# Will this change to a Trainium2 kernel pass its check?

The kernel runs 3 model parts in a row (nemotron, olmoe, olmo) on the 8 cores of one Trainium2 chip. It is written with Tile and Bass and kept as a source tree under src/, which a build step joins into one file. The check builds it, runs it in the instruction-level simulator with the race detector on, and compares the outputs with a reference. The source before the change passes.

## The change

~~~diff
--- a/src/common/stages.py
+++ b/src/common/stages.py
@@ -8,6 +8,7 @@
     "e.attend",
     "e.rows",
     "e.share",
+    "e.late",
     "e.overflow",
     "e.gather",
     "e.expand",
--- a/src/nemotron/down.py
+++ b/src/nemotron/down.py
@@ -56,6 +56,7 @@
         move_out(L, k, by_columns(L.part_right)[:, k], ps[:], L.rstd_rows[:, 0:1])
     scatter_rows(L, L.parts_right[:], L.part_right[:])
 def send_below(L):
+    below(L, (2,))
     flat = lambda tile: tile[:].rearrange("p q c -> p (q c)")
     L.xchg.scatter(flat(L.parts_below), flat(L.part_below), "R (h S a) f -> S (R h a) f", sizes={"h": 2})
 
--- a/src/nemotron/finish.py
+++ b/src/nemotron/finish.py
@@ -62,6 +62,9 @@
         open_sums(nc, [ps], lambda _: [(dense(L.sel_below[h]), x2[:, at(h, q)]) for h in range(2)])
         add_parts(L, ps, dense(rowsel), L.parts_below, L.parts_below[:, q])
         move_out(L, q, below[:, q], ps[:], L.c_own[0:TR, 2:3])
+    L.rest = right, below
+def send_rest(L):
+    right, below = L.rest
     pieces = [(lambda r: L.right[TR * r : TR * (r + 1), :], right[:])]
     for h in range(2):
         rows, first = slice(LATE * h, LATE * (h + 1)), lambda r: L.below[LATE * r : LATE * (r + 1), :]
--- a/src/nemotron/plan.py
+++ b/src/nemotron/plan.py
@@ -14,11 +14,11 @@
     "tail": Span(SIDE + 24 * KIB, 8 * KIB, "n.project", "n.finish"),
     "part": Span(MID + 54 * KIB, 9216, "n.down", "n.finish"),
     "recv": Span(R3, 4096, "n.down", "n.finish"),
-    "recv_late": Span(R2 + 6144, 5120, "n.down", "e.share"),
-    "x2_rows": Span(R2, 6144, "n.project", "e.share"),
+    "recv_late": Span(R2 + 6144, 5120, "n.down", "e.late"),
+    "x2_rows": Span(R2, 6144, "n.project", "e.late"),
     "x_rows": Span(MID + 8 * KIB, 4096, "n.finish", "n.finish"),
-    "late_rows": Span(SIDE, 5120, "e.share", "e.share"),
-    "keep": Span(R1, 4096, "n.start", "e.share"),
+    "late_rows": Span(R3 + 4096, 5120, "e.late", "e.finish"),
+    "keep": Span(R1, 4096, "n.start", "e.late"),
 }
 BANKS = {
     "warm": 7, "warm_x": 6, "warm_mix": 2, "warm_x2": 6,
--- a/src/olmoe/attend.py
+++ b/src/olmoe/attend.py
@@ -7,13 +7,13 @@
 from src.olmoe.config import D, DC, HD, HL, KT, NEG, SCORE_SCALE, T
 from src.olmoe.loads import load_rest
 def make_room(L):
-    L.st_every = L.sb.shared.tile([N_CORES, 2 * T], F32, "st_every")
+    L.st_every = L.sb.make.tile([N_CORES, 2 * T], F32, "st_every")
     return (L.st_every,)
 def start(L):
     load_rest(L)
     transpose_x(L)
     input_rms(L)
-def attend(L):
+def attend(L, meanwhile):
     L.ps_qk, L.ps_v = L.ps("qk", [T, 2, DC]), L.ps("v", [T, DC])
     L.st = L.sb.work.tile([T, 2], F32, "st")
     project(L, L.ps_qk[:, 0], "w_q")
@@ -22,12 +22,11 @@
     row_sum(L, 1)
     rotation_tables(L)
     send_row_sums(L)
-    L.xchg.settle("sum")
     rotate(L)
     project(L, L.ps_v[:], "w_v")
     value_rows(L)
     raw_scores(L)
-    keep_warm(L, 8)
+    meanwhile()
     norm_factors(L)
     keep_warm(L, 8)
     mix(L)
--- a/src/olmoe/finish.py
+++ b/src/olmoe/finish.py
@@ -7,7 +7,7 @@
     L.full = [[L.sb.full.tile([T, DT], BF16, f"full{t}{m}") for m in range(TEAM)] for t in range(2)]
     halves = [t for team in L.full for t in team]
     for t in halves:
-        L.nc.gpsimd.memset(t[:], 0.0)
+        L.nc.vector.memset(t[:], 0.0)
     return L.hid_all, *halves
 def finish(L, x_next):
     L.xchg.hand_on(x_next, slice(0, NEXT_T), L.y[0:NEXT_T, :].unsqueeze(1))
--- a/src/olmoe/plan.py
+++ b/src/olmoe/plan.py
@@ -12,7 +12,8 @@
     "work": Span(MID + 32 * KIB, 20 * KIB, "e.attend", "e.rows"),
     "part": Span(SIDE + 10 * KIB, 4096, "e.rows", "e.rows"),
     "x2_rows": Span(SIDE + 14 * KIB, 4096, "e.share", "e.share"),
-    "shared": Span(R3, 9216, "e.attend", "e.gather"),
+    "x2": Span(R3, 4096, "e.attend", "e.gather"),
+    "parts": Span(R3 + 4096, 4096, "e.attend", "e.share"),
     "hid_all": Span(SIDE + 8 * KIB, 4 * KIB, "e.gather", "e.down"),
     "full": Span(SIDE + 12 * KIB, 8 * KIB, "e.gather", "o.start"),
     "junk": Span(R4, 4096, "e.gather", "e.gather"),
--- a/src/olmoe/rows.py
+++ b/src/olmoe/rows.py
@@ -7,12 +7,13 @@
 from src.olmoe.routing import assign_slots, count_tokens, slots_on_partitions, spread_gates
 TRANSFERS = 2
 def make_room(L):
-    L.parts = L.sb.shared.tile([128, D], BF16, "parts")
-    L.x2 = L.sb.shared.tile([T, D], BF16, "x2")
+    L.parts = L.sb.parts.tile([128, D], BF16, "parts")
+    L.x2 = L.sb.x2.tile([T, D], BF16, "x2")
     return L.parts, L.x2
 def rows(L):
     L.stream.load("e_gate_1", half_loads(L, 1, "w_gate"))
     send_partial_rows(L)
+    L.xchg.settle("sum")
     spread_gates(L)
     spread_expert_gain(L)
     assign_slots(L)
--- a/src/schedule.py
+++ b/src/schedule.py
@@ -30,6 +30,7 @@
 from src.olmoe.overflow import overflow
 from src.olmoe.plan import BANKS as E_BANKS
 from src.olmoe.rows import TRANSFERS, make_room, rows, share
+WARM_X = 14
 WARM_X2 = 10
 WARM_K = 5
 def run(p):
@@ -57,7 +58,8 @@
     e_prepare.finish_constants(e)
     n_finish.fill_selectors(n)
     e.x = e.sb.x.tile([NEXT_T, NEXT_D], BF16, "e_x")
-    with n.xchg.block("sum", (*n_down.make_room(n), e.x), n_down.TRANSFERS, own_sends=True):
+    room = (*n_down.make_room(n), e.x, *e_attend.make_room(e))
+    with n.xchg.block("sum", room, n_down.TRANSFERS + 1, own_sends=True):
         n_down.send_next(n)
         n_finish.own_centers(n, e.ownsel)
         enter("n.finish")
@@ -67,29 +69,27 @@
         e_loads.load_ahead(e, n.xchg.sent(e.x))
         e_prepare.spread_input_gain(e)
         n_down.right(n)
+        keep_warm(e, WARM_X)
         enter("e.attend")
         e_attend.start(e)
-        n_down.below(n, (2,))
-        n_down.send_below(n)
+        e_attend.attend(e, lambda: n_down.send_below(n))
 def olmoe(enter, n, e, o):
-    enter("e.attend")
-    with e.xchg.block("row_sums", e_attend.make_room(e), 1, own_sends=True):
-        e_attend.attend(e)
     n_finish.store_next(n, e.x)
     enter("e.rows")
-    with e.xchg.block("rows", (*make_room(e), *n_finish.make_late_room(n)), TRANSFERS + n_finish.TRANSFERS, own_sends=True):
+    with e.xchg.block("rows", make_room(e), TRANSFERS, own_sends=True):
         rows(e)
         enter("e.share")
         share(e)
+        enter("e.late")
         n_finish.sum_rest(n, e.rowsel)
-        e.xchg.settle("row_sums")
         e.xchg.settle("rows")
     enter("e.overflow")
     overflow(e)
     keep_warm(e, WARM_X2)
     enter("e.gather")
     o.x_halves = o.sb.x_halves.tile([B, 2 * D], BF16, "x_halves")
-    with e.xchg.block("hidden", (*e_finish.make_room(e), o.x_halves), e_finish.TRANSFERS, own_sends=True):
+    room = (*e_finish.make_room(e), o.x_halves, *n_finish.make_late_room(n))
+    with e.xchg.block("hidden", room, e_finish.TRANSFERS + n_finish.TRANSFERS, own_sends=True):
         e_gather(e)
         enter("e.expand")
         e_expand(e)
@@ -101,6 +101,7 @@
         enter("e.finish")
         o_loads.load_values(o)
         e_finish.finish(e, o.x_halves)
+        n_finish.send_rest(n)
         e.xchg.settle("hidden")
         early_keys(o)
 def olmo(enter, n, e, o, p):
~~~

## Review

The change moves the late rows of the first layer to the hidden block, merges two exchange blocks and moves several tiles. Which files does src/ hold, so that the placement, exchange and stage code can be located?

~~~text
$ wc -l src/*
     1 src/NAME
   206 src/build.py
    15 src/common/activations.py
    76 src/common/arena.py
    20 src/common/base.py
    61 src/common/collect.py
    46 src/common/constants.py
    60 src/common/exchange.py
    41 src/common/layer.py
    32 src/common/norms.py
    42 src/common/order.py
    58 src/common/pe.py
    29 src/common/routes.py
    10 src/common/softmax.py
    22 src/common/stages.py
    54 src/common/stream.py
    20 src/common/token_rows.py
    17 src/main.py
   157 src/nemotron/attend.py
    22 src/nemotron/config.py
    60 src/nemotron/down.py
    77 src/nemotron/finish.py
    14 src/nemotron/gathered.py
    62 src/nemotron/loads.py
   121 src/nemotron/norm1.py
    46 src/nemotron/norm2.py
    30 src/nemotron/plan.py
    60 src/nemotron/project.py
    71 src/nemotron/qkv.py
    53 src/nemotron/start.py
    56 src/nemotron/up.py
    41 src/olmo/config.py
    71 src/olmo/finish.py
    53 src/olmo/loads.py
    66 src/olmo/mlp.py
    26 src/olmo/plan.py
    58 src/olmo/prepare.py
    60 src/olmo/project.py
    68 src/olmo/qkv.py
    35 src/olmo/scores.py
    59 src/olmo/values.py
   120 src/olmoe/attend.py
    30 src/olmoe/config.py
    60 src/olmoe/down.py
    80 src/olmoe/experts.py
    23 src/olmoe/finish.py
    31 src/olmoe/loads.py
    54 src/olmoe/overflow.py
    38 src/olmoe/plan.py
    52 src/olmoe/prepare.py
    59 src/olmoe/routing.py
    41 src/olmoe/rows.py
   127 src/schedule.py
  2891 total
~~~

The listing gives src/common/arena.py as a likely owner of memory. How does src/common/arena.py turn Span entries into memory, and what does it check about stages and overlap?

~~~text
$ cat -n src/common/arena.py | sed -n '1,76p'
1	from collections import Counter
2	from contextlib import contextmanager
3	from itertools import combinations
4	from types import SimpleNamespace
5	from typing import NamedTuple
6	from src.common.base import BF16, F32, KIB, bytes_of
7	from src.common.stages import STAGES
8	SBUF_BYTES = 212832
9	BANK_BYTES = 2 * KIB
10	LOW = 0
11	MID = 64 * KIB
12	SIDE = 128 * KIB
13	R0 = 160 * KIB
14	R1 = R0 + 2560
15	R2 = R1 + 4096
16	R3 = R2 + 12288
17	R4 = R3 + 9216
18	R5 = R4 + 9216
19	R6 = R5 + 5632
20	class Span(NamedTuple):
21	    at: int
22	    size: int
23	    first: str
24	    last: str
25	    def holds(self, stage):
26	        return STAGES.index(self.first) <= STAGES.index(stage) <= STAGES.index(self.last)
27	    def meets(self, other):
28	        bytes_meet = self.at < other.at + other.size and other.at < self.at + self.size
29	        return bytes_meet and (self.holds(other.first) or other.holds(self.first))
30	class Area:
31	    def __init__(self, arena, name, span):
32	        self.arena, self.name, self.span, self.next = arena, name, span, 0
33	    def tile(self, shape, dtype, name, at=None):
34	        start = self.next if at is None else at
35	        end = start + bytes_of(shape, dtype)
36	        self.next = max(self.next, end)
37	        assert end <= self.span.size, f"{self.name}: {name} ends {end - self.span.size} bytes too late"
38	        assert self.span.holds(self.arena.now), f"{self.name} is not there in {self.arena.now}"
39	        return self.arena.sbuf.tile(shape, dtype, name=name, offset=self.span.at + start)
40	    def slots(self, n, shape, dtype, name):
41	        for turn in range(1 << 30):
42	            yield self.tile(shape, dtype, name, at=turn % n * bytes_of(shape, dtype))
43	class Banks:
44	    def __init__(self, arena, plan):
45	        self.arena, self.plan, self.turns = arena, plan, Counter()
46	        for name in plan:
47	            assert isinstance(plan[name], int) or self._ring(name), f"{name} has no banks"
48	    def _ring(self, name):
49	        while isinstance(self.plan[name], str):
50	            name = self.plan[name]
51	        return name
52	    def __call__(self, name, shape=None, dtype=F32):
53	        ring = self._ring(name)
54	        bank = self.plan[ring]
55	        if not isinstance(bank, int):
56	            bank = bank[self.turns[ring] % len(bank)]
57	            self.turns[ring] += 1
58	        shape = shape or [128, BANK_BYTES // (2 if dtype == BF16 else 4)]
59	        return self.arena.psum.tile(shape, dtype, name=f"ps_{name}", offset=BANK_BYTES * bank)
60	class Arena:
61	    def __init__(self, sbuf, psum, plans):
62	        self.sbuf, self.psum, self.plans, self.now = sbuf, psum, plans, STAGES[0]
63	        spans = {f"{layer}.{name}": span for layer, plan in plans.items() for name, span in plan.items()}
64	        for name, span in spans.items():
65	            assert span.at % 32 == 0 and span.at + span.size <= SBUF_BYTES, f"{name} is outside SBUF"
66	        for (a, one), (b, other) in combinations(spans.items(), 2):
67	            assert not one.meets(other), f"{a} and {b} share bytes in one stage"
68	    def enter(self, stage):
69	        assert STAGES.index(stage) >= STAGES.index(self.now), f"{stage} comes before {self.now}"
70	        self.now = stage
71	    def areas(self, layer):
72	        return SimpleNamespace(**{k: Area(self, f"{layer}.{k}", span) for k, span in self.plans[layer].items()})
73	@contextmanager
74	def open_arena(tc, plans):
75	    with tc.tile_pool(name="sbuf", bufs=1) as sbuf, tc.psum_pool(name="psum", bufs=1) as psum:
76	        yield Arena(sbuf, psum, plans)
~~~

arena.py asserts that spans meeting in a stage do not share bytes, and the order of stages decides which spans meet. Which spans does src/nemotron/plan.py hold before the change?

~~~text
$ cat -n src/nemotron/plan.py | sed -n '1,30p'
1	from src.common.arena import LOW, MID, R1, R2, R3, SIDE, Span
2	from src.common.base import KIB
3	AREAS = {
4	    "w_up": Span(LOW, 54 * KIB, "n.start", "n.up"),
5	    "w_qkv": Span(SIDE, 30 * KIB, "n.start", "n.attend"),
6	    "w_o": Span(R3, 18 * KIB, "n.start", "n.project"),
7	    "w_down": Span(MID, 54 * KIB, "n.up", "n.down"),
8	    "x": Span(R2, 12 * KIB, "n.start", "n.attend"),
9	    "u": Span(LOW + 54 * KIB, 9984, "n.attend", "n.attend"),
10	    "work": Span(MID, 54 * KIB, "n.start", "n.project"),
11	    "mix_all": Span(MID + 54 * KIB, 9216, "n.attend", "n.project"),
12	    "x2_all": Span(LOW + 54 * KIB, 9216, "n.project", "n.up"),
13	    "norm2": Span(SIDE, 16 * KIB, "n.project", "n.up"),
14	    "tail": Span(SIDE + 24 * KIB, 8 * KIB, "n.project", "n.finish"),
15	    "part": Span(MID + 54 * KIB, 9216, "n.down", "n.finish"),
16	    "recv": Span(R3, 4096, "n.down", "n.finish"),
17	    "recv_late": Span(R2 + 6144, 5120, "n.down", "e.share"),
18	    "x2_rows": Span(R2, 6144, "n.project", "e.share"),
19	    "x_rows": Span(MID + 8 * KIB, 4096, "n.finish", "n.finish"),
20	    "late_rows": Span(SIDE, 5120, "e.share", "e.share"),
21	    "keep": Span(R1, 4096, "n.start", "e.share"),
22	}
23	BANKS = {
24	    "warm": 7, "warm_x": 6, "warm_mix": 2, "warm_x2": 6,
25	    "c_row": 6, "xT": (0, 1, 2, 3, 4, 5, 6), "b_a": 7, "tabs": 3, "rstd": 3, "rep": (0, 4),
26	    "kk": 7, "z": (5, 6, 4), "zv": 2, "kr": 2, "vp": 3, "gt": (1, 7, 3, 3),
27	    "s": (1, 0, 7), "pT": (1, 0, 7), "o": (5, 6, 3), "cb": 4,
28	    "gb2": 3, "x2": (3, 4, 6), "sums": 5, "x2_rows": (7, 0), "tot": 7,
29	    "up": (0, 1, 2, 5, 6), "down": (3, 4, 7, 6, 0, 1, 2, 5, 7), "c_own": 4, "sum": (4, 7, 6, 0), "late_sum": (5, 6, 7),
30	}
~~~

The call of n_down.below moves into send_below. What do below and send_below do in src/nemotron/down.py, and how many transfers belong to the block sum?

~~~text
$ cat -n src/nemotron/down.py | sed -n '1,60p'
1	from src.common.base import ACT, BF16
2	from src.common.norms import times
3	from src.common.token_rows import by_columns, scatter_rows
4	from src.nemotron.config import FF_T, NEXT_D, NEXT_T, T
5	from src.nemotron.loads import load_fourth
6	TRANSFERS = 4
7	def make_room(L):
8	    L.parts = L.sb.recv.tile([NEXT_T, NEXT_D], BF16, "n_parts")
9	    L.parts_right = L.sb.recv_late.tile([NEXT_T, 1024], BF16, "parts_right")
10	    L.parts_below = L.sb.recv_late.tile([NEXT_T, 3, 512], BF16, "parts_below")
11	    return L.parts, L.parts_right, L.parts_below
12	def below_columns(h, q):
13	    return 1024 * h + 512 * q if q < 2 else NEXT_D + 512 * h
14	def tile_of(L, i, column):
15	    w, at = (L.w["w_down", 0], column) if column < NEXT_D else (L.w["w_down", 1], column - NEXT_D)
16	    return w[i][:, at : at + 512]
17	def move_out(L, k, out, ps, scale):
18	    if k % 2:
19	        L.nc.scalar.activation(out=out, in_=ps, func=ACT.Copy, scale=scale)
20	    else:
21	        times(L.nc, out, ps, scale)
22	def products(L, banks, columns, tiles):
23	    for i in tiles:
24	        for ps, column in zip(banks, columns):
25	            L.nc.tensor.matmul(
26	                ps[:], lhsT=L.hid[i][:, 0:NEXT_T], rhs=tile_of(L, i, column), start=i == 0, stop=i == FF_T - 1
27	            )
28	def products_below(L, banks, qs):
29	    for i in range(FF_T):
30	        for ps, q in zip(banks, qs):
31	            for h in range(2):
32	                L.nc.tensor.matmul(
33	                    ps[64 * h : 64 * (h + 1), :], lhsT=L.hid[i][:, NEXT_T:T], rhs=tile_of(L, i, below_columns(h, q)),
34	                    start=i == 0, stop=i == FF_T - 1,
35	                )
36	def send_next(L):
37	    part, columns = L.sb.part.tile([NEXT_T, NEXT_D], BF16, "part_next"), range(0, NEXT_D, 512)
38	    banks = [L.ps("down") for _ in columns]
39	    products(L, banks, columns, range(FF_T))
40	    for k, ps in enumerate(banks):
41	        move_out(L, k, by_columns(part)[:, k], ps[:], L.rstd_rows[:, 0:1])
42	    scatter_rows(L, L.parts[:], part[:])
43	    load_fourth(L, L.xchg.sent(L.parts))
44	    L.part_below = L.sb.part.tile([NEXT_T, 3, 512], BF16, "part_below")
45	    L.part_right = L.sb.part.tile([NEXT_T, 1024], BF16, "part_right")
46	def below(L, qs):
47	    banks = [L.ps("down") for _ in qs]
48	    products_below(L, banks, qs)
49	    for q, ps in zip(qs, banks):
50	        move_out(L, q, L.part_below[:, q], ps[:], L.rstd_rows[:, 1:2])
51	def right(L):
52	    columns = (NEXT_D, NEXT_D + 512)
53	    banks = [L.ps("down") for _ in columns]
54	    products(L, banks, columns, range(FF_T))
55	    for k, ps in enumerate(banks):
56	        move_out(L, k, by_columns(L.part_right)[:, k], ps[:], L.rstd_rows[:, 0:1])
57	    scatter_rows(L, L.parts_right[:], L.part_right[:])
58	def send_below(L):
59	    flat = lambda tile: tile[:].rearrange("p q c -> p (q c)")
60	    L.xchg.scatter(flat(L.parts_below), flat(L.part_below), "R (h S a) f -> S (R h a) f", sizes={"h": 2})
~~~

The attention now runs inside the block sum. What does src/olmoe/attend.py send, wait for and read, and on which engines?

~~~text
$ cat -n src/olmoe/attend.py | sed -n '1,80p'
1	from src.common.base import ACT, ALU, BF16, F32, N_CORES, bcast_lead
2	from src.common.norms import inverse_rms, inverse_sqrt, share_sums, square_sum, times, totals_along, totals_down
3	from src.common.pe import (
4	    accumulate, by_dve, in_banks, keep_warm, row_to_all, spread_rows, times_gain, transposed,
5	)
6	from src.common.softmax import exp_rows, normalize_rows
7	from src.olmoe.config import D, DC, HD, HL, KT, NEG, SCORE_SCALE, T
8	from src.olmoe.loads import load_rest
9	def make_room(L):
10	    L.st_every = L.sb.shared.tile([N_CORES, 2 * T], F32, "st_every")
11	    return (L.st_every,)
12	def start(L):
13	    load_rest(L)
14	    transpose_x(L)
15	    input_rms(L)
16	def attend(L):
17	    L.ps_qk, L.ps_v = L.ps("qk", [T, 2, DC]), L.ps("v", [T, DC])
18	    L.st = L.sb.work.tile([T, 2], F32, "st")
19	    project(L, L.ps_qk[:, 0], "w_q")
20	    row_sum(L, 0)
21	    project(L, L.ps_qk[:, 1], "w_k")
22	    row_sum(L, 1)
23	    rotation_tables(L)
24	    send_row_sums(L)
25	    L.xchg.settle("sum")
26	    rotate(L)
27	    project(L, L.ps_v[:], "w_v")
28	    value_rows(L)
29	    raw_scores(L)
30	    keep_warm(L, 8)
31	    norm_factors(L)
32	    keep_warm(L, 8)
33	    mix(L)
34	def transpose_x(L):
35	    L.xT = L.sb.x_work.tile([128, KT, T], BF16, "xT")
36	    columns = transposed(L, [L.x[:, k::KT] for k in range(KT)])
37	    in_banks(L, "xT", L.xT[:], 4, columns, BF16, times_gain(L, L.ga, 4))
38	def input_rms(L):
39	    L.rstd = L.sb.const.tile([T, 1], F32, "e_rstd")
40	    inverse_rms(L.nc, L.rstd[:], L.x[:], L.sb.x_work.tile([T, D], BF16, "sq_junk")[:], L.eps)
41	def project(L, out, name):
42	    accumulate(L.nc, out, zip((L.xT[:, i] for i in range(KT)), L.w[name]))
43	def rotation_tables(L):
44	    nc, work = L.nc, L.sb.work
45	    ps_g = L.ps("g", [T, 2 * DC])
46	    row_to_all(nc, ps_g[:], L.gqk_row[:].rearrange("o i c -> o (i c)"), L.c.ones[0:1])
47	    ps_r = L.ps("r", [T, 2, HD // 2])
48	    for i, name in enumerate(("cos", "sin")):
49	        spread_rows(nc, ps_r[:, i], L.rows[name][:].rearrange("a (j f) -> a j f", j=8), L.spread)
50	    cs = work.tile([T, 2, HD // 2], F32, "cs")
51	    nc.vector.tensor_copy(out=cs[:], in_=ps_r[:])
52	    shape = [T, 4 * HL, HD // 2]
53	    L.gc, L.gs = (work.tile(shape, F32, name) for name in ("gc", "gs"))
54	    g = ps_g[:].rearrange("p (n e) -> p n e", n=4 * HL)
55	    for out, i in ((L.gc, 0), (L.gs, 1)):
56	        nc.vector.tensor_tensor(out=out[:], in0=g, in1=bcast_lead(cs[:, i], 4 * HL), op=ALU.mult)
57	def row_sum(L, i):
58	    junk = L.sb.work.tile([T, DC], F32, f"st_junk{i}")
59	    square_sum(L.nc, L.st[:, i : i + 1], L.ps_qk[:, i], junk[:], scale=L.rstd[:])
60	def send_row_sums(L):
61	    ps = L.ps("st", [1, 2, T])
62	    for i in range(2):
63	        L.nc.tensor.matmul(ps[:, i], lhsT=L.st[:, i : i + 1], rhs=L.c.ident_f[:], start=True, stop=True)
64	    share_sums(L, L.st_every, ps[:].rearrange("o i t -> o (i t)"), L.sb.make, L.nc.scalar.copy)
65	def rotate(L):
66	    nc, work = L.nc, L.sb.work
67	    src = L.ps_qk[:].rearrange("p i c -> p (i c)")
68	    a, b = (work.tile([T, 2 * HL, 2, HD // 2], F32, f"rot_{n}") for n in "ab")
69	    for out, t in ((a, L.gc), (b, L.gs)):
70	        nc.vector.scalar_tensor_tensor(
71	            out=out[:].rearrange("p i w e -> p (i w e)"), in0=src, scalar=L.rstd[:],
72	            in1=t[:].rearrange("p n e -> p (n e)"), op0=ALU.mult, op1=ALU.mult,
73	        )
74	    L.qk = work.tile([T, 2 * HL, 2, HD // 2], BF16, "qk")
75	    nc.vector.tensor_tensor(out=L.qk[:, :, 0], in0=a[:, :, 0], in1=b[:, :, 1], op=ALU.subtract)
76	    nc.vector.tensor_tensor(out=L.qk[:, :, 1], in0=a[:, :, 1], in1=b[:, :, 0], op=ALU.add)
77	def value_rows(L):
78	    L.v = L.sb.work.tile([T, HL, HD], BF16, "e_v")
79	    L.nc.scalar.activation(
80	        out=L.v[:].rearrange("p h e -> p (h e)"), in_=L.ps_v[:], func=ACT.Copy, scale=L.rstd[:]
~~~

Those files show the hazard: products_below with q 2 now runs after work tiles of e.attend such as gc and qk. Where do the w_down tiles lie in src/nemotron/loads.py?

~~~text
$ cat -n src/nemotron/loads.py | sed -n '1,62p'
1	from src.common.base import BF16, F32, N_CORES
2	from src.common.stream import Load, cut
3	from src.nemotron.config import D, FF_T, HEADS, KT, NEXT_D, ROT, T, TH, TQ, XB, XC
4	def by_partition(w):
5	    return w.rearrange("(b p c) f -> p b c f", b=XB, p=128)
6	def load_inputs(L, make_identities, ones_under):
7	    nc, ins, work = L.nc, L.ins, L.sb.work
8	    L.g1 = work.tile([128, KT], BF16, "g1")
9	    g_a = ins["g_a"][:].rearrange("(b p c) -> p b c", b=XB, p=128)
10	    L.stream.small("n_gain", [Load(L.g1, g_a, L.g1[:].rearrange("p (b c) -> p b c", b=XB))])
11	    L.x = [L.sb.x.tile([TH + 1, 2, D // XB], BF16, f"x{b}") for b in range(XB)]
12	    L.b_row = work.tile([128, D // XB], BF16, "b_row")
13	    nc.vector.memset(L.b_row[:].bitcast(F32), 0.0)
14	    make_identities(L)
15	    ones = [ones_under(L, 0, nc.vector), ones_under(L, 1, nc.gpsimd)]
16	    x = ins["x"].rearrange("(a p) (b f) -> b p a f", p=TH, b=XB)
17	    for b in range(XB):
18	        L.stream.single(Load(L.x[b], x[b], L.x[b][0:TH]), ones)
19	    L.trig = work.tile([2 * TQ, T // TQ, ROT], BF16, "trig")
20	    loads = [Load(L.b_row, ins["b_a"][:].rearrange("(b f) -> b f", b=XB), L.b_row[0:XB])]
21	    for i, name in enumerate(("cos", "sin")):
22	        loads.append(Load(L.trig, ins[name].rearrange("(q s) f -> q s f", q=TQ), L.trig[i * TQ : (i + 1) * TQ]))
23	    L.stream.small("n_vectors", loads)
24	def k_q_v(L):
25	    loads = []
26	    for name, n in (("w_k", XC), ("w_q", 4), ("w_v", XC)):
27	        for b in range(XB):
28	            some, slices = cut(L.sb.w_qkv, f"{name}{b}", by_partition(L.ins[name])[:, b], [n] * (XC // n))
29	            loads += some
30	            L.w.setdefault(name, []).extend(slices)
31	    return loads
32	def out_proj(L):
33	    wo = L.ins["w_o"].rearrange("(r h p) f -> h p r f", r=N_CORES, h=HEADS)
34	    loads, L.w["w_o"] = zip(*(cut(L.sb.w_o, f"wo{h}", wo[h], [N_CORES]) for h in range(HEADS)))
35	    return sum(loads, [])
36	def norm2_gains(L):
37	    names = ("g_m", "b_m")
38	    L.gb2_rows = [L.sb.work.tile([KT, 128], BF16, f"{name}_rows") for name in names]
39	    return [Load(t, L.ins[name][:].rearrange("(k p) -> k p", p=128)) for t, name in zip(L.gb2_rows, names)]
40	def up_proj(L, n, lo, hi):
41	    wu = L.ins["w_up"].rearrange("(r n p) f -> n p r f", r=N_CORES, n=3)
42	    loads, slices = cut(L.sb.w_up, f"wu{n}_{lo}", wu[n][:, lo:hi], [hi - lo])
43	    L.w["w_up"] |= {(n, r): one for r, one in zip(range(lo, hi), slices)}
44	    return loads
45	def down_proj(L, g):
46	    wd = L.ins["w_down"].rearrange("(i p) f -> p i f", p=128)
47	    columns, tiles = (slice(NEXT_D, D), [3, 3, 3]) if g else (slice(0, NEXT_D), [3, 3, 2, 1])
48	    loads, L.w["w_down", g] = cut(L.sb.w_down, f"wd{g}", wd[:, :, columns], tiles)
49	    return loads
50	def load_first(L):
51	    L.w = {"w_up": {}}
52	    L.stream.load("n_first", k_q_v(L) + out_proj(L) + up_proj(L, 0, 0, 2) + up_proj(L, 0, 2, 4))
53	    L.stream.load("n_gains", norm2_gains(L))
54	def load_second(L):
55	    L.stream.load("n_second", up_proj(L, 0, 4, 6) + up_proj(L, 0, 6, 7), L.xchg.sent(L.mix_all[1].tile))
56	def load_third(L, behind):
57	    cuts = [(0, 7, 8)] + [(n, r, r + 2) for n in (1, 2) for r in range(0, N_CORES, 2)]
58	    loads = sum([up_proj(L, *one) for one in cuts] + [down_proj(L, g) for g in range(2)], [])
59	    L.stream.load("n_third", loads[:-2], behind)
60	    L.last_loads = loads[-2:]
61	def load_fourth(L, behind):
62	    L.stream.load("n_fourth", L.last_loads, behind)
~~~

The w_down tiles g 1 end the span that work now overlies before products_below reads them. What sizes do T, DC, HL, HD, FF_T and NEXT_D have?

~~~text
$ grep -rnE '^(T|D|DC|HL|HD|KT|FF_T|NEXT_D|NEXT_T|XC|CAP|TH)\b|^[A-Z_, ]+ = ' src
src/nemotron/norm1.py:5:ON_ACT = (1, 4, 7, 9, 11)
src/nemotron/norm1.py:6:N_DVE = 4
src/nemotron/down.py:6:TRANSFERS = 4
src/nemotron/config.py:2:T = 192
src/nemotron/config.py:3:D = 3072
src/nemotron/config.py:4:ROT = 32
src/nemotron/config.py:5:HEADS = 3
src/nemotron/config.py:6:FF = 9216
src/nemotron/config.py:7:KT = D // 128
src/nemotron/config.py:8:NO = 3
src/nemotron/config.py:9:FF_T = FF // N_CORES // 128
src/nemotron/config.py:10:EPS = 1e-5
src/nemotron/config.py:11:SCORE_SCALE = 0.088388348
src/nemotron/config.py:12:MASKED = -(2.0**100)
src/nemotron/config.py:13:TH = 96
src/nemotron/config.py:14:TP = T + 128 - TH
src/nemotron/config.py:15:C_COLS = 128
src/nemotron/config.py:16:XB = 2
src/nemotron/config.py:17:XC = KT // XB
src/nemotron/config.py:18:TQ = 24
src/nemotron/config.py:19:NEXT_T, NEXT_D = 128, 2048
src/nemotron/plan.py:3:AREAS = {
src/nemotron/plan.py:23:BANKS = {
src/nemotron/up.py:7:LATE_UP = 2
src/nemotron/finish.py:8:LATE = (T - NEXT_T) // N_CORES
src/nemotron/finish.py:9:TRANSFERS = 2
src/nemotron/attend.py:14:LATE_V = 6
src/nemotron/attend.py:47:        L = self.L
src/nemotron/qkv.py:4:LATE = 4
src/schedule.py:34:WARM_K = 5
src/common/token_rows.py:3:TR = 16
src/common/token_rows.py:4:STEP = 7
src/common/token_rows.py:5:SPREAD = TR * STEP
src/common/stages.py:1:STAGES = (
src/common/base.py:4:ALU = mybir.AluOpType
src/common/base.py:5:ACT = mybir.ActivationFunctionType
src/common/base.py:6:AXIS = mybir.AxisListType
src/common/base.py:7:ENG = mybir.EngineType
src/common/base.py:8:N_CORES = 8
src/common/base.py:9:GROUPS = [list(range(N_CORES))]
(123 lines in all)
~~~

The sizes are asked of all the config files in src, while the library decides the outcome of a read after a tile has been replaced. Which pages and lines of docs describe a tile with an offset whose memory is taken by a later tile?

~~~text
$ grep -rnE 'offset=|released|use after|stale|overlap|deadlock' docs
(library or docs, not printed)
~~~

The docs grep pointed to line 29 of docs/trainium-docs/programming-models/02-tile.md and its section on tile offsets. What do the lines of that page say about reading a tile after another tile took its bytes?

~~~text
$ grep -rnE '[Oo]ffset|earlier tile|same bytes|refuse|raises|deadlock|program order' docs/trainium-docs/programming-models/02-tile.md
(library or docs, not printed)
~~~

The config grep showed the nemotron values but was cut before the olmoe ones. Which DC, HL, HD and T does src/olmoe/config.py set, so that the end of gc in work can be added up?

~~~text
$ cat -n src/olmoe/config.py | sed -n '1,30p'
1	from src.common.base import EVERY, N_CORES
2	T = 128
3	D = 2048
4	DC = D // N_CORES
5	HL = 2
6	HD = 128
7	X = 32
8	XC = X // N_CORES
9	TEAM = 4
10	XT = XC * TEAM
11	DT = D // TEAM
12	F = 512
13	CAP = 32
14	KT = D // 128
15	EPS = 1e-05
16	SCORE_SCALE = 0.088388348
17	NEG = -1.0e30
18	NEXT_T = 48
19	def input_shard_spec():
20	    return {
21	        "w_q": (None, EVERY),
22	        "w_k": (None, EVERY),
23	        "w_v": (None, EVERY),
24	        "w_o": (EVERY, None),
25	        "g_qn": (EVERY,),
26	        "g_kn": (EVERY,),
27	        "w_gate": (EVERY, None, None),
28	        "w_up": (EVERY, None, None),
29	        "w_down": ("core_a", None, ("core_b", "hbm")),
30	    }
~~~

The page says a tile's first write waits for the last use of tiles written earlier on its bytes. DC 256 and HL 2 put gc over wd1_0. Does src fix the scheduler's order, and which engines does src/main.py hold in program order?

~~~text
$ cat -n src/main.py | sed -n '1,17p'
1	from src.common.base import ENG
2	from src.common.layer import Program, open_program
3	from src.nemotron.config import input_shard_spec as nemotron_spec
4	from src.nemotron.plan import AREAS as NEMOTRON
5	from src.olmo.config import input_shard_spec as olmo_spec
6	from src.olmo.plan import AREAS as OLMO
7	from src.olmoe.config import input_shard_spec as olmoe_spec
8	from src.olmoe.plan import AREAS as OLMOE
9	from src.schedule import run
10	def input_shard_spec():
11	    specs = {"nemotron": nemotron_spec(), "olmoe": olmoe_spec(), "olmo": olmo_spec()}
12	    return {f"{layer}_{name}": axes for layer, spec in specs.items() for name, axes in spec.items()}
13	def tile_stack_nemotron_olmoe_olmo_b_kernel(tc, ins, outs):
14	    plans = {"nemotron": NEMOTRON, "olmoe": OLMOE, "olmo": OLMO}
15	    engines = {ENG.PE, ENG.Activation, ENG.DVE, ENG.Pool, ENG.SP}
16	    with open_program(tc, plans) as arena, tc.manual_schedule(engines=engines):
17	        run(Program(tc, arena, ins, outs))
~~~

src/main.py lines 15 and 16 hold PE, Activation, DVE, Pool and SP in written order, so products_below keeps its place behind raw_scores on PE. Do the lines of raw_scores read qk on PE, and where do they place tiles in work?

~~~text
$ cat -n src/olmoe/attend.py | sed -n '80,120p'
80	        out=L.v[:].rearrange("p h e -> p (h e)"), in_=L.ps_v[:], func=ACT.Copy, scale=L.rstd[:]
81	    )
82	def raw_scores(L):
83	    qkT = L.sb.work.tile([HD, 2 * HL, T], BF16, "qkT")
84	    blocks = [L.qk[:, i].rearrange("p w e -> p (w e)") for i in range(2 * HL)]
85	    in_banks(L, "qkT", qkT[:], 2 * HL, transposed(L, blocks), BF16, by_dve(L))
86	    L.ps_s = L.ps("s", [T, HL, T])
87	    for h in range(HL):
88	        L.nc.tensor.matmul(L.ps_s[:, h], lhsT=qkT[:, h], rhs=qkT[:, HL + h], start=True, stop=True)
89	def norm_factors(L):
90	    ps = L.ps("rn", [T, T + 1])
91	    totals_along(L, ps[:, 0:T], L.st_every, slice(T, 2 * T))
92	    totals_down(L, ps[:, T : T + 1], L.st_every, slice(0, T))
93	    L.rn = L.sb.work.tile([T, T + 1], F32, "rn")
94	    inverse_sqrt(L.nc, L.rn[:], ps[:], L.eps, 1.0 / D)
95	def mix(L):
96	    nc, tile = L.nc, L.sb.work.tile
97	    s = tile([T, HL, T], F32, "s")
98	    top, total = (tile([T, HL], F32, name) for name in ("top", "total"))
99	    p = tile([T, HL, T], BF16, "p")
100	    for h in range(HL):
101	        one = slice(h, h + 1)
102	        nc.vector.scalar_tensor_tensor(
103	            out=s[:, h], in0=L.ps_s[:, h], scalar=L.rn[:, T : T + 1], in1=L.rn[:, 0:T], op0=ALU.mult, op1=ALU.mult
104	        )
105	        nc.vector.tensor_tensor_reduce(
106	            out=s[:, h], in0=s[:, h], in1=L.causal[:], scale=SCORE_SCALE, scalar=4 * NEG,
107	            op0=ALU.add, op1=ALU.max, accum_out=top[:, one],
108	        )
109	        times(nc, top[:, one], top[:, one], -1.0)
110	        exp_rows(nc, s[:, h], s[:, h], top[:, one], total[:, one])
111	    for h in range(HL):
112	        one = total[:, h : h + 1]
113	        normalize_rows(nc, [(p[:, h], s[:, h])], one, one)
114	    pT = tile([T, HL, T], BF16, "pT")
115	    in_banks(L, "pT", pT[:], HL, transposed(L, [p[:, h] for h in range(HL)]), BF16, by_dve(L))
116	    ps_m = L.ps("m", [HD, HL, T])
117	    for h in range(HL):
118	        nc.tensor.matmul(ps_m[:, h], lhsT=L.v[:, h], rhs=pT[:, h], start=True, stop=True)
119	    L.mixT = tile([HD, HL, T], BF16, "mixT")
120	    nc.scalar.copy(out=L.mixT[:], in_=ps_m[:])
~~~

raw_scores at src/olmoe/attend.py lines 84 to 88 transposes qk and multiplies it with PE matmuls, before meanwhile runs; line 83 places qkT in work. That completes the cycle with gc over wd1_0. Does the changed kernel stop at the build as a cycle of waits?

## Verdict

1. The change moves below(L, (2,)) from before attend to meanwhile, behind raw_scores.
2. Place: w_down lies at MID. wd0 takes 9 x 2048 x 2 = 36864 bytes, so wd1_0 starts at MID+36864. work starts at MID+32768, so its byte 4096 meets wd1_0. Before gc, work holds st, two junk tiles (2 x 1024) and cs (512): more than 2560 bytes. gc adds 8 x 64 x 4 = 2048 and so ends past byte 4096, over wd1_0. The Span list misses this (arena.py lines 27 to 29), because w_down is declared only to n.down.
3. Before: the last products_below ran ahead of all work tiles, so gc waited for finished matmuls.
4. Now: gc waits for the last use of wd1_0 (Tile page, tile offsets), which is products_below (down.py lines 28 to 35). src/main.py lines 15 and 16 hold PE in written order, behind raw_scores. raw_scores reads qk (attend.py line 84), made by rotate from gc. This is a cycle.
5. The sum block has 4 + 1 transfers (down.py line 6 and the diff).
6. Open: late_rows over parts was not closed, nor was the vector memset. The cycle likely stops the build before any of these matters.

Forecast: deadlock.

## The check

~~~text
tile_stack_nemotron_olmoe_olmo_b.py: 51 modules, 2744 lines
E   concourse.bass_interp.DeadlockException: Deadlock detected!
E   Tile wo_0_1851 (needed by I-5982, InstRemoteWaitInc from src/common/stream.py:31) is waiting for a slot of tag 'offset=155648 bytes=8192 bufs=1 align_bytes=32' of pool 'sbuf' (bufs=1); live tiles on the bytes of that tag's free slots: hid0_1300, hid1_1301, hid2_1302, hid3_1303, hid4_1304, hid5_1305, hid6_1306, hid7_1307, hid8_1308.
E   Tile gc_1958 (needed by I-1960, InstTensorTensor from src/olmoe/attend.py:55) is waiting for a slot of tag 'offset=100896 bytes=2048 bufs=1 align_bytes=32' of pool 'sbuf' (bufs=1); live tiles on the bytes of that tag's free slots: wd1_0_1154.
E   Tile e_v_1992 (needed by I-1993, InstActivation from src/olmoe/attend.py:78) is waiting for a slot of tag 'offset=110112 bytes=512 bufs=1 align_bytes=32' of pool 'sbuf' (bufs=1); live tiles on the bytes of that tag's free slots: wd1_3_1155.
E   If tiles on the same bytes must be live at the same time, give one of them other bytes, for example with offset= or a larger ring window.
Core 0 deadlocked waiting for tile slot wo_0_1851 (space=SB, bytes=1048576, tag=Some("offset=155648 bytes=8192 bufs=1 align_bytes=32_sbuf_95")) in I-5982
Core 0 deadlocked waiting for tile slot gc_1958 (space=SB, bytes=262144, tag=Some("offset=100896 bytes=2048 bufs=1 align_bytes=32_sbuf_95")) in I-1960
Core 0 deadlocked waiting for tile slot e_v_1992 (space=SB, bytes=65536, tag=Some("offset=110112 bytes=512 bufs=1 align_bytes=32_sbuf_95")) in I-1993
(cores stuck: [0]; every core's waits and its program are in check.log)
1 failed
~~~

## Finding the cause

The build stopped at gc over wd1_0, e_v over wd1_3 and wo_0 over the hid tiles, as the trace of the change said for gc. Which other tiles or waits does check.log name, and do matmuls of src/nemotron/down.py stand among them?

~~~text
$ grep -rnE 'down\.py|attend\.py|waiting|deadlock' check.log
2:Core 0, ins I-5983, InstRemoteWaitInc from src/common/stream.py:31 deadlocked waiting for instruction I-5982, InstRemoteWaitInc from src/common/stream.py:31 to start in instruction I-5983
3:Core 0, ins I-5984, InstRemoteWaitInc from src/common/stream.py:31 deadlocked waiting for instruction I-5983, InstRemoteWaitInc from src/common/stream.py:31 to start in instruction I-5984
4:Core 0, ins I-5985, InstRemoteWaitInc from src/common/stream.py:31 deadlocked waiting for instruction I-5984, InstRemoteWaitInc from src/common/stream.py:31 to start in instruction I-5985
5:Core 0, ins I-5986, InstRemoteWaitInc from src/common/stream.py:31 deadlocked waiting for instruction I-5985, InstRemoteWaitInc from src/common/stream.py:31 to start in instruction I-5986
6:Core 0, ins I-5987, InstNoOp from src/common/stream.py:31 deadlocked waiting for instruction I-5985, InstRemoteWaitInc from src/common/stream.py:31 to start in instruction I-5987
7:Core 0, ins I-5987, InstNoOp from src/common/stream.py:31 deadlocked waiting for instruction I-5982, InstRemoteWaitInc from src/common/stream.py:31 to start in instruction I-5987
8:Core 0, ins I-5987, InstNoOp from src/common/stream.py:31 deadlocked waiting for instruction I-5984, InstRemoteWaitInc from src/common/stream.py:31 to start in instruction I-5987
9:Core 0, ins I-5987, InstNoOp from src/common/stream.py:31 deadlocked waiting for instruction I-5986, InstRemoteWaitInc from src/common/stream.py:31 to start in instruction I-5987
10:Core 0, ins I-5987, InstNoOp from src/common/stream.py:31 deadlocked waiting for instruction I-5983, InstRemoteWaitInc from src/common/stream.py:31 to start in instruction I-5987
11:Core 0, ins I-1857, BassTileCriticalSection from src/common/stream.py:31 deadlocked waiting for instruction I-5985, InstRemoteWaitInc from src/common/stream.py:31 to start in instruction I-1857
12:Core 0, ins I-1857, BassTileCriticalSection from src/common/stream.py:31 deadlocked waiting for instruction I-5987, InstNoOp from src/common/stream.py:31 to start in instruction I-1857
13:Core 0, ins I-1857, BassTileCriticalSection from src/common/stream.py:31 deadlocked waiting for instruction I-5982, InstRemoteWaitInc from src/common/stream.py:31 to start in instruction I-1857
14:Core 0, ins I-1857, BassTileCriticalSection from src/common/stream.py:31 deadlocked waiting for instruction I-5984, InstRemoteWaitInc from src/common/stream.py:31 to start in instruction I-1857
15:Core 0, ins I-1857, BassTileCriticalSection from src/common/stream.py:31 deadlocked waiting for instruction I-5986, InstRemoteWaitInc from src/common/stream.py:31 to start in instruction I-1857
16:Core 0, ins I-1857, BassTileCriticalSection from src/common/stream.py:31 deadlocked waiting for instruction I-5983, InstRemoteWaitInc from src/common/stream.py:31 to start in instruction I-1857
[cut]
~~~

The log question stays with the result above. For a patch that lets the later order stand, which lines of lib/concourse/tile.py say what an arrival wait covers, and whether a ready signal or a broadcast covers its sources?

~~~text
$ grep -rnE 'def wait_inc|def remote_dma_broadcast_einops|def settled|own sources|its sources|the source|arrival.*cover' lib/concourse/tile.py
(library or docs, not printed)
~~~

The lines above are asked for the release of a source. For the load of e_gate_1 over x_rows, which calls does gather_rows make in src/common/token_rows.py?

~~~text
$ cat -n src/common/token_rows.py | sed -n '1,20p'
1	from src.common.exchange import STACK, TOKEN_ROWS
2	from src.common.pe import accumulate
3	TR = 16
4	STEP = 7
5	SPREAD = TR * STEP
6	def by_columns(tile):
7	    return tile[:].rearrange("p (n c) -> p n c", c=512)
8	def flat(selector):
9	    return selector[:].rearrange("p a i -> p (a i)")
10	def dense(selector):
11	    return selector[:, :, 0]
12	def scatter_rows(L, parts, part):
13	    L.xchg.scatter(parts, part, TOKEN_ROWS)
14	def gather_rows(L, out, rows):
15	    L.xchg.gather(out, rows[0:SPREAD:STEP], STACK)
16	def open_sums(nc, banks, pairs):
17	    for n, ps in enumerate(banks):
18	        accumulate(nc, ps[:], pairs(n), stop=False)
19	def add_parts(L, ps, selector, parts, column):
20	    accumulate(L.nc, ps[:], [(selector, column)], start=False, each=L.xchg.reader(parts))
~~~

The message names gc behind wd1_0, e_v behind wd1_3 and wo_0 behind hid; the shown lines of check.log name no matmul of src/nemotron/down.py. The grep pointed to wait_inc at line 727 of lib/concourse/tile.py: which later instructions wait for its arrivals?

~~~text
$ cat -n lib/concourse/tile.py | sed -n '727,806p'
(library or docs, not printed)
~~~

The docstring is asked for above. The load of e_gate_1 over x_rows also turns on whether the race detector sees a send's source as read at its arrival. Which lines of lib/concourse/bass_interp.py name that?

~~~text
$ grep -rnE 'local_sem|self.?send|remote.*(read|source).*(clock|race)|race.*remote' lib/concourse/bass_interp.py
(library or docs, not printed)
~~~

The same question needs the writers and readers around MID. Which lines of src settle a block or load from the stream, so that the order of e_gate_1 and settle of sum can be kept or changed?

~~~text
$ grep -rnE 'settle\(|stream\.load\(|x_work|sb\.work|\bbelow\(|send_below' src
src/nemotron/norm1.py:15:    nc, work, ident = L.nc, L.sb.work, L.c.ident
src/nemotron/norm1.py:28:    L.g1f = L.sb.work.tile([128, KT], F32, "g1f")
src/nemotron/norm1.py:43:    nc, work = L.nc, L.sb.work
src/nemotron/norm1.py:58:    nc, ac, work = L.nc, L.ac, L.sb.work
src/nemotron/norm1.py:88:    L.rope_t = L.sb.work.tile([128, 2, T], BF16, "rope_t")
src/nemotron/norm1.py:95:    L.c_bc = L.sb.work.tile([128, T], F32, "c_bc")
src/nemotron/norm1.py:106:    nc, work = L.nc, L.sb.work
src/nemotron/down.py:46:def below(L, qs):
src/nemotron/down.py:58:def send_below(L):
src/nemotron/down.py:59:    below(L, (2,))
src/nemotron/start.py:24:    L.idc = L.sb.work.tile([TH + 1, 2, TH], BF16, "idc")
src/nemotron/start.py:28:    nc, work, keep = L.nc, L.sb.work, L.sb.keep
src/nemotron/start.py:42:    nc, work = L.nc, L.sb.work
src/nemotron/project.py:32:    nc, work = L.nc, L.sb.work
src/nemotron/loads.py:7:    nc, ins, work = L.nc, L.ins, L.sb.work
src/nemotron/loads.py:38:    L.gb2_rows = [L.sb.work.tile([KT, 128], BF16, f"{name}_rows") for name in names]
src/nemotron/loads.py:52:    L.stream.load("n_first", k_q_v(L) + out_proj(L) + up_proj(L, 0, 0, 2) + up_proj(L, 0, 2, 4))
src/nemotron/loads.py:53:    L.stream.load("n_gains", norm2_gains(L))
src/nemotron/loads.py:55:    L.stream.load("n_second", up_proj(L, 0, 4, 6) + up_proj(L, 0, 6, 7), L.xchg.sent(L.mix_all[1].tile))
src/nemotron/loads.py:59:    L.stream.load("n_third", loads[:-2], behind)
src/nemotron/loads.py:62:    L.stream.load("n_fourth", L.last_loads, behind)
src/nemotron/attend.py:32:    L.x_own = L.sb.work.tile([128, 2, 384], BF16, "x_own")
src/nemotron/attend.py:39:        tile = L.sb.work.tile
src/nemotron/attend.py:91:    nc, work = L.nc, L.sb.work
src/nemotron/qkv.py:44:    gr = (L.sb.keep if name == "up" else L.sb.work).tile([128, 128], BF16, f"gr_{name}")
src/nemotron/qkv.py:50:    L.kcs = L.sb.work.tile([128, 2, T], BF16, "kcs")
src/nemotron/qkv.py:54:    L.k_rot = L.sb.work.tile([128, 2, T], BF16, "k_rot")
src/nemotron/qkv.py:65:    L.vt = L.sb.work.tile([128, T], BF16, "vt")
src/schedule.py:66:        n_down.below(n, (0, 1))
src/schedule.py:75:        e_attend.attend(e, lambda: n_down.send_below(n))
src/schedule.py:85:        e.xchg.settle("rows")
src/schedule.py:105:        e.xchg.settle("hidden")
src/schedule.py:128:        p.settle(read=(o.row_b,), written=(o.ss_mine, o.a_mine, o.b_mine, o.z_mine, o.d_mine, o.v_new))
src/common/layer.py:14:    def settle(self, read=(), written=()):
src/common/exchange.py:32:    def settle(self, name):
src/olmoe/experts.py:17:    L.stream.load("e_down", down_loads(L))
src/olmoe/routing.py:9:    every = L.sb.work.tile([T, X], F32, "gates_all")
src/olmoe/routing.py:15:    nc, n, work, const = L.nc, XT + XC, L.sb.work.tile, L.sb.const.tile
src/olmoe/routing.py:37:    nc, gates, work = L.nc, L.rows["gates"], L.sb.work.tile
src/olmoe/rows.py:14:    L.stream.load("e_gate_1", half_loads(L, 1, "w_gate"))
(66 lines in all)
~~~

The docstring of wait_inc says that a core's later writes to the buffers in acquire_for_writing (those that peers or its own local_sem= sends read) wait, so e_gate_1 before settle of sum stays a likely risk; the grep of bass_interp.py did not show how the detector treats sources. Does the kernel pass with the last products_below ahead of the work tiles again?

The message names gc at offset 100896 waiting for wd1_0, e_v at 110112 waiting for wd1_3, and wo_0 waiting for the hid tiles. gc (src/olmoe/attend.py lines 53 to 56) lies at MID + 32768 + 2592 = 100896 for 2048 bytes, so it ends at 102944, past the start of wd1_0 at MID + 36864 = 102400. Its first write waits for the last use of wd1_0, which is in products_below. The new line 59 of src/nemotron/down.py, below(L, (2,)), puts those matmuls behind raw_scores on PE, which src/main.py lines 15 and 16 keep in written order. raw_scores needs qk, which rotate makes from gc, so each side waits for the other. hid, read by the same matmuls, holds wo_0. The cause is that line of the change.

~~~diff
--- a/src/nemotron/down.py
+++ b/src/nemotron/down.py
@@ -56,7 +56,6 @@
         move_out(L, k, by_columns(L.part_right)[:, k], ps[:], L.rstd_rows[:, 0:1])
     scatter_rows(L, L.parts_right[:], L.part_right[:])
 def send_below(L):
-    below(L, (2,))
     flat = lambda tile: tile[:].rearrange("p q c -> p (q c)")
     L.xchg.scatter(flat(L.parts_below), flat(L.part_below), "R (h S a) f -> S (R h a) f", sizes={"h": 2})
 
--- a/src/schedule.py
+++ b/src/schedule.py
@@ -72,6 +72,7 @@
         keep_warm(e, WARM_X)
         enter("e.attend")
         e_attend.start(e)
+        n_down.below(n, (2,))
         e_attend.attend(e, lambda: n_down.send_below(n))
 def olmoe(enter, n, e, o):
     n_finish.store_next(n, e.x)
~~~

The build likely finds no cycle, because the last matmuls on wd1 and hid again precede the work tiles on PE, while the send stays behind the row sums. The check likely passes. The open risk is a data race between the e_gate_1 load and the unsettled send of x_rows.

~~~text
tile_stack_nemotron_olmoe_olmo_b.py: 51 modules, 2744 lines
Relative error of output 0 in the simulator: 6.171e-03
Relative error of output 1 in the simulator: 7.142e-03
Relative error of output 2 in the simulator: 8.684e-03
1 passed
~~~

The fix was run again with one part left out at a time (lines of the changed kernel):
- src/nemotron/down.py:59: needed; without it: E   concourse.bass_interp.DeadlockException: Deadlock detected!
- src/schedule.py:75: needed; without it: E   concourse.bass_interp.WorkerFailure: Worker process crashed during simulation: 1 (exit code 1), 2 (exit code 1), 3 (exit code 1), 4 (exit code 1), 5 (exit code 1), 6 (exit code 1), 7 (exit code 1)

## Why

The change put below(L, (2,)) into send_below (src/nemotron/down.py), which attend calls through meanwhile, after raw_scores. Its matmuls read wd1_0. The tile gc, 2048 bytes at offset 100896, reaches past the start of wd1_0 at 102400, and the message shows gc waiting for wd1_0. The manual_schedule region (src/main.py) lists PE, and inside it a listed engine issues in written order (02-tile.md), so those matmuls stay behind raw_scores, which reads qk, made by rotate from gc: a cycle. With below called after e_attend.start, ahead of attend, the check passed; with the call also left in send_below, it deadlocked again. The message also names e_v behind wd1_3 and wo_0 behind hid; the runs do not isolate the three waits.

In these runs, the last matmuls on wd1_0 held when written ahead of gc and deadlocked when written behind raw_scores.

Read before the verdict: src/common/arena.py:1-76, src/nemotron/plan.py:1-30, src/nemotron/down.py:1-60, src/olmoe/attend.py:1-80, src/nemotron/loads.py:1-62, src/olmoe/config.py:1-30, src/main.py:1-17, src/olmoe/attend.py:80-120.
